# Will this change to a Trainium2 kernel pass its check?

The kernel runs 3 model parts in a row (eva02, sana, gemma270) on the 8 cores of one Trainium2 chip. It is written with Tile and Bass and kept as a source tree under src/, which a build step joins into one file. The check builds it, runs it in the instruction-level simulator with the race detector on, and compares the outputs with a reference. The source before the change passes.

## The change

~~~diff
--- a/src/common/exchange.py
+++ b/src/common/exchange.py
@@ -62,6 +62,10 @@
         m, s = self.m, self.m.nc.sync
         total = (CORES - 1) * ENGINES
         s.wait_ge(there, (s.partition_id() == 0) * total)
+        self.name_after(None, whole)
+    def name_after(self, mark, whole):
+        m, s = self.m, self.m.nc.sync
+        m.sp.wait(mark)
         s.clobber_nop([s.lower_ap(whole)])
         m.also[m.sp.mark(s.nop())] = [whole]
     def settle(self, *arrivals):
--- a/src/eva02/attend.py
+++ b/src/eva02/attend.py
@@ -1,6 +1,5 @@
 from concourse import mybir
-from src.common import warm
-from src.eva02 import peaks
+from src.eva02 import peaks, qkv
 OP = mybir.AluOpType
 ACT = mybir.ActivationFunctionType
 SUM_BANKS = {0: (4, 5), 1: (6, 7)}
@@ -61,9 +60,10 @@
         peaks.find(m, L, 0, tile, 2 * (tile % 3))
         if tile == 4:
             peaks.round_peaks(m, L, 0, 0)
-        if tile == 7:
-            peaks.move_peaks(m, L, 0, 0, 6)
-        warm.keep(m, 7, 1)
+        qkv.project_v(m, L, tile)
+    m.stream.done("e_qkv", L.v_done)
+    L.early_free = [L.v_done]
+    peaks.move_peaks(m, L, 0, 0, 6)
     peaks.score(m, L, 1, 0, 4)
     peaks.round_peaks(m, L, 0, 1)
     peaks.move_peaks(m, L, 0, 1, 7)
--- a/src/eva02/layer.py
+++ b/src/eva02/layer.py
@@ -34,20 +34,13 @@
     for n in "qk":
         rope.products(m, L, n, 0)
     norm_in.leave(m, L, 1, strided, [act, dve, act, dve])
-    qkv.project_v(m, L, 0)
     for n in "qk":
         rope.combine(m, L, n, 0)
-    qkv.project(m, L, "k", 1, cols)
-    qkv.keep_v(m, L, 0)
-    rope.products(m, L, "k", 1)
-    qkv.project(m, L, "q", 1, cols)
-    rope.combine(m, L, "k", 1)
-    rope.products(m, L, "q", 1)
-    qkv.project_v(m, L, 1)
-    m.stream.done("e_qkv", L.v_done)
-    L.early_free = [L.v_done]
-    rope.combine(m, L, "q", 1)
-    qkv.keep_v(m, L, 1)
+    for n in "kq":
+        qkv.project(m, L, n, 1, cols)
+        rope.products(m, L, n, 1)
+    for n in "kq":
+        rope.combine(m, L, n, 1)
 def rest(m, L, cols, rows, with_half):
     clear_old(m, L)
     marks = project.project(m, L, rows)
--- a/src/eva02/qkv.py
+++ b/src/eva02/qkv.py
@@ -1,6 +1,6 @@
 from concourse import mybir
 ACT = mybir.ActivationFunctionType
-BANKS = {("q", 0): 0, ("k", 0): 1, ("v", 0): 2, ("q", 1): 3, ("k", 1): 4, ("v", 1): 5}
+BANKS = {("q", 0): 0, ("k", 0): 1, ("q", 1): 3, ("k", 1): 4}
 def project(m, L, n, g, cols):
     bank = BANKS[n, g]
     w = m.stream.use("e_qkv", "qk".index(n))
@@ -13,23 +13,20 @@
     mark = m.act.mark(m.nc.scalar.activation(dst, m.psum.bank(bank), ACT.Identity, bias=cols.col(f"eva02_b_{n}", 0), scale=1.0))
     m.bank_free(mark, bank)
     L.raw_at[n, g] = mark
-def project_v(m, L, g):
-    bank = BANKS["v", g]
-    w = m.stream.use("e_qkv", 2)
-    m.bank_wait(bank)
-    for tile in range(4):
-        out = m.psum.bank(bank)[:, tile * 128 : (tile + 1) * 128]
-        at = g * 512 + tile * 128
-        for k in range(8):
-            m.pe.wait(L.hT_at[g][k])
-            inst = m.nc.tensor.matmul(out, L.hT[:, k, at : at + 128], w[:, k, :], start=k == 0, stop=k == 7)
+def project_v(m, L, tile):
+    bank, w = 6 + tile // 4, m.stream.use("e_qkv", 2)
+    if tile % 4 == 0:
+        m.bank_wait(bank)
+    out = m.psum.bank(bank)[:, (tile % 4) * 128 : (tile % 4 + 1) * 128]
+    for k in range(8):
+        inst = m.nc.tensor.matmul(out, L.hT[:, k, tile * 128 : (tile + 1) * 128], w[:, k, :], start=k == 0, stop=k == 7)
     L.v_done = m.pe.mark(inst)
-def keep_v(m, L, g):
-    bank = BANKS["v", g]
+    if tile % 4 == 3:
+        keep_v(m, L, tile // 4, bank)
+def keep_v(m, L, g, bank):
     m.act.wait(L.v_done, L.va_ones)
     src = m.psum.bank(bank).rearrange("p (t h e) -> p t h e", t=4, h=2)
     for h in range(2):
-        mark = m.act.mark(m.nc.scalar.copy(L.va[:, g * 4 : g * 4 + 4, h, 0:64], src[:, :, h, :]))
-    m.bank_free(mark, bank)
-    L.va_at = mark
+        L.va_at = m.act.mark(m.nc.scalar.copy(L.va[:, g * 4 : g * 4 + 4, h, 0:64], src[:, :, h, :]))
+    m.bank_free(L.va_at, bank)
 
--- a/src/gemma270/ffn.py
+++ b/src/gemma270/ffn.py
@@ -46,6 +46,7 @@
     done = dve.mark(v.tensor_copy(flat, m.psum.bank(7, 80)))
     m.bank_free(done, 7)
     got = m.exchange.spread("parts", L.parts, flat, [done], repeat="R p c -> S p R c")
+    L.parts_at = got
     dve.wait(got)
     for n in (4, 2):
         dve.wait(dve.mark(v.tensor_tensor(L.parts[:, 0:n, :], L.parts[:, 0:n, :], L.parts[:, n : 2 * n, :], OP.add)))
--- a/src/schedule.py
+++ b/src/schedule.py
@@ -13,12 +13,13 @@
 SANA_COLS = [("sana_g_a", 9), ("sana_b_a", 9), ("sana_g_m", 9), ("sana_b_m", 9), ("sana_b_q", 9), ("sana_b_mup", 12)]
 ROWS = [("eva02_b_gate", 0, 0), ("sana_b_o", 0, 1344), ("eva02_b_up", 32, 0), ("sana_b_mdown", 32, 1344)]
 ROWS += [("sana_b_k", 64, 0), ("sana_b_v", 64, 1152), ("eva02_b_o", 96, 0), ("eva02_b_down", 96, 1024)]
-def store(nc, out, sent, own):
-    for rows, target in order.halves(own, order.blocks(out[:, :])[0]):
-        nc.sync.dma_start(out=target, in_=rows)
+def store(nc, out, sent, own, a=0, b=64):
+    if b == 64:
+        for rows, target in order.halves(own, order.blocks(out[:, :])[0]):
+            nc.sync.dma_start(out=target, in_=rows)
     target = out[:, :].rearrange("(i s r) d -> i s r d", s=8, r=2)
     source = sent.rearrange("(s r i) d -> i s r d", s=8, r=2)
-    nc.sync.dma_start(out=target[:, 1:8], in_=source[:, 1:8], cond=nc.sync.partition_id() == 0)
+    nc.sync.dma_start(out=target[a:b, 1:8], in_=source[a:b, 1:8], cond=nc.sync.partition_id() == 0)
 def program(tc, ins, outs):
     nc = tc.nc
     y0_all = nc.dram_tensor("y0_all", [1024, 1024], outs[0].dtype)[:, :]
@@ -84,10 +85,12 @@
         there.append(m.exchange.to_first("y1", y1_all, S.y, [S.y_at]))
         gemma.attention(m, G, S.y_at)
         m.exchange.await_at_first(there[1], y1_all)
-    store(nc, outs[1], y1_all, S.y)
+    store(nc, outs[1], y1_all, S.y, 0, 32)
     with m.section("gemma270_rest"):
         m.preload("Gelu_apprx_tanh")
         gemma.rest(m, G)
+        m.exchange.name_after(G.parts_at, y1_all)
         m.exchange.settle()
+    store(nc, outs[1], y1_all, S.y, 32, 64)
     nc.sync.dma_start(out=outs[2][:, :], in_=G.rows[0:16, :])
 
~~~

## Review

The change moves the V projection of EVA02 into the attention score loop and splits the store of y1_all in two. Which files make up src/, and where are exchange, bank and wait helpers likely to be set?

~~~text
$ wc -l src/*
    1 src/NAME
  206 src/build.py
   57 src/common/arena.py
  113 src/common/consts.py
   21 src/common/dense.py
   68 src/common/exchange.py
   77 src/common/machine.py
   26 src/common/norm.py
    5 src/common/order.py
   56 src/common/stream.py
   39 src/common/turn.py
    6 src/common/warm.py
   91 src/eva02/attend.py
   10 src/eva02/config.py
   67 src/eva02/ffn.py
   36 src/eva02/hidden.py
   67 src/eva02/layer.py
   33 src/eva02/norm_in.py
   38 src/eva02/peaks.py
   60 src/eva02/plan.py
   36 src/eva02/project.py
   34 src/eva02/qkv.py
   25 src/eva02/rope.py
   46 src/eva02/tokens.py
   75 src/gemma270/attend.py
   10 src/gemma270/cache.py
    8 src/gemma270/config.py
   75 src/gemma270/ffn.py
   15 src/gemma270/layer.py
   70 src/gemma270/plan.py
   29 src/gemma270/project.py
   60 src/gemma270/qkv.py
   25 src/gemma270/rms.py
   15 src/gemma270/tables.py
   13 src/main.py
   13 src/sana/config.py
   58 src/sana/ffn.py
   24 src/sana/layer.py
   36 src/sana/mix.py
   15 src/sana/norm_in.py
   48 src/sana/plan.py
   28 src/sana/project.py
   49 src/sana/qkv.py
   92 src/schedule.py
 1976 total
~~~

The listing gave the files and their line counts, with exchange.py at 68 lines and machine.py at 77. What do the exchange functions await_at_first, settle and spread wait for, and which semaphores do they count?

~~~text
$ cat -n src/common/exchange.py | sed -n '1,68p'
1	from concourse.replica_groups import get_cc_xor_peer_info, get_hbm_peer
2	from src.common.arena import FP32, WIDTH
3	ARMS, CORES = 128, 8
4	ENGINES = 8
5	def route_to_first(logical):
6	    peer = get_cc_xor_peer_info(logical, logical % CORES)
7	    mask, kept = peer.peer_dma_mask, 0
8	    for bit in range(16):
9	        if mask >> bit & 1 and kept.bit_count() < ENGINES:
10	            kept |= 1 << bit
11	    assert kept.bit_count() == ENGINES
12	    return peer.peer_pid, peer.peer_routing_id, kept
13	class Exchange:
14	    PAIR_ENGINES = 16
15	    def __init__(self, m):
16	        self.m = m
17	        self.at = 0
18	        self.sent = {}
19	    def box(self, name, shape, dtype):
20	        n = WIDTH[dtype]
21	        for d in shape[1:]:
22	            n *= d
23	        t = self.m.sbuf.place(name, shape, dtype, "mail", self.at)
24	        self.at += -(-n // 32) * 32
25	        return t
26	    def semaphores(self, name):
27	        return self.m.tc.alloc_semaphore(f"{name}_there"), self.m.tc.alloc_semaphore(f"{name}_here")
28	    def spread(self, name, out, in_, after, **pattern):
29	        m = self.m
30	        there, here = self.semaphores(name)
31	        m.pool.wait(*after)
32	        m.nc.gpsimd.remote_dma_broadcast_einops(out, in_, remote_sem=there, local_sem=here, **pattern)
33	        self.sent[name] = (here, m.nc.gpsimd.remote_dma_broadcast_local_sem_inc, None)
34	        return (there, 16, None)
35	    def hello(self):
36	        out = self.box("hello", [128, 8, 2], FP32)
37	        return self.spread("hello", out, self.m.const["zero"][:, 0:2], [self.m.const["ones_at"]], repeat="R p c -> S p R c")
38	    def to_peer(self, name, out, in_, after):
39	        m, g = self.m, self.m.nc.gpsimd
40	        there, here = self.semaphores(name)
41	        m.pool.wait(*after)
42	        for arm in g.switch_core_id(n=ARMS):
43	            peer = get_hbm_peer(arm.pa)
44	            assert peer.peer_dma_mask.bit_count() == self.PAIR_ENGINES
45	            g.remote_dma(out, in_, there, here, peer.peer_pid, peer.peer_routing_id, peer.peer_dma_mask)
46	        self.sent[name] = (here, self.PAIR_ENGINES, None)
47	        return (there, self.PAIR_ENGINES, None)
48	    def to_first(self, name, whole, in_, after):
49	        m, g = self.m, self.m.nc.gpsimd
50	        there, here = self.semaphores(name)
51	        m.pool.wait(*after)
52	        for arm in g.switch_core_id(n=ARMS):
53	            rank = arm.logical % CORES
54	            if rank:
55	                g.remote_dma(whole[rank * 128 : (rank + 1) * 128, :], in_, there, here, *route_to_first(arm.logical))
56	            else:
57	                g.sem_inc(here, ENGINES)
58	        self.sent[name] = (here, ENGINES, None)
59	        m.named.append(whole)
60	        return there
61	    def await_at_first(self, there, whole):
62	        m, s = self.m, self.m.nc.sync
63	        total = (CORES - 1) * ENGINES
64	        s.wait_ge(there, (s.partition_id() == 0) * total)
65	        s.clobber_nop([s.lower_ap(whole)])
66	        m.also[m.sp.mark(s.nop())] = [whole]
67	    def settle(self, *arrivals):
68	        self.m.pool.wait(*self.sent.values(), *arrivals)
~~~

The listing placed the shared helpers in src/common, so machine.py likely holds the marks and the bank bookkeeping. How do mark, wait, bank_wait and bank_free work, and what does the also table do?

~~~text
$ cat -n src/common/machine.py | sed -n '1,77p'
1	from contextlib import contextmanager
2	from concourse import mybir
3	from src.common import arena
4	class Lane:
5	    def __init__(self, tc, engine, name):
6	        self.e = engine
7	        self.sem = tc.alloc_semaphore(f"{name}_count")
8	        self.n, self.seen, self.section = 0, {}, None
9	    def enter(self, section):
10	        self.n, self.section = 0, section
11	        self.seen = {k: v for k, v in self.seen.items() if k[1] is None}
12	    def mark(self, inst):
13	        inst.then_inc(self.sem, 1)
14	        self.n += 1
15	        return (self.sem, self.n, self.section)
16	    @property
17	    def so_far(self):
18	        return (self.sem, self.n, self.section)
19	    def wait(self, *marks):
20	        for m in marks:
21	            if isinstance(m, list):
22	                self.wait(*m)
23	            elif m is not None and m[2] in (None, self.section):
24	                sem, value, section = m
25	                key = (id(sem), section)
26	                if self.seen.get(key, 0) < value:
27	                    self.e.wait_ge(sem, value)
28	                    self.seen[key] = value
29	class Batch:
30	    def __init__(self, tc, name):
31	        self.sem = tc.alloc_semaphore(name)
32	        self.n = 0
33	    def add(self, lane, out, in_):
34	        lane.e.dma_start(out=out, in_=in_).then_inc(self.sem, 16)
35	        self.n += 16
36	    @property
37	    def all(self):
38	        return (self.sem, self.n, None)
39	class Machine:
40	    def __init__(self, tc, ins):
41	        nc = tc.nc
42	        self.tc, self.nc, self.ins = tc, nc, ins
43	        self.pe = Lane(tc, nc.tensor, "pe")
44	        self.act = Lane(tc, nc.scalar, "act")
45	        self.dve = Lane(tc, nc.vector, "dve")
46	        self.pool = Lane(tc, nc.gpsimd, "pool")
47	        self.sp = Lane(tc, nc.sync, "sp")
48	        self.lanes = (self.pe, self.act, self.dve, self.pool, self.sp)
49	        self.sbuf = arena.Sbuf(nc)
50	        self.psum = arena.Psum(nc)
51	        self.const = {}
52	        self.stream = None
53	        self.exchange = None
54	    @contextmanager
55	    def section(self, name):
56	        done = {}
57	        for lane in self.lanes:
58	            lane.enter(name)
59	        self.psum.free = [None] * 8
60	        before = {i.name for i in self.nc.all_instructions()}
61	        with self.tc.tile_critical(name=name, done=done):
62	            self.also, self.named = {}, []
63	            yield self
64	            body = [i for i in self.nc.all_instructions() if i.name not in before]
65	            mine = [*self.sbuf.touched(body), self.psum.t[:], *self.named]
66	            for lane in self.lanes[:4]:
67	                if lane.n:
68	                    done[(lane.sem, lane.n)] = mine
69	            for (sem, value, _), tensors in self.also.items():
70	                done[(sem, value)] = tensors
71	    def preload(self, function):
72	        self.nc.scalar.preload_act_table(getattr(mybir.ActivationFunctionType, function))
73	    def bank_wait(self, bank):
74	        self.pe.wait(self.psum.free[bank])
75	    def bank_free(self, mark, *banks):
76	        for b in banks:
77	            self.psum.free[b] = mark
~~~

The listing gave schedule.py 92 lines. What is the order of the sections, and where do the exchanges stand?

~~~text
$ cat -n src/schedule.py | sed -n '1,80p'
1	from src.common import consts, order
2	from src.common.arena import Shelf
3	from src.common.exchange import Exchange
4	from src.common.machine import Machine
5	from src.common.stream import Stream
6	from src.eva02 import attend, layer as eva02, project, tokens
7	from src.eva02.plan import Plan as EvaPlan, loads as eva_loads
8	from src.gemma270 import cache, layer as gemma, tables as gemma_tables
9	from src.gemma270.plan import Plan as GemmaPlan, cols as gemma_cols, load_cache, loads as gemma_loads
10	from src.sana import layer as sana, norm_in
11	from src.sana.plan import Plan as SanaPlan, loads as sana_loads
12	EVA_COLS = [("eva02_g_m", 8), ("eva02_b_m", 8), ("eva02_g_hid", 11), ("eva02_b_hid", 11), ("eva02_b_q", 1), ("eva02_b_k", 1), ("eva02_b_v", 1)]
13	SANA_COLS = [("sana_g_a", 9), ("sana_b_a", 9), ("sana_g_m", 9), ("sana_b_m", 9), ("sana_b_q", 9), ("sana_b_mup", 12)]
14	ROWS = [("eva02_b_gate", 0, 0), ("sana_b_o", 0, 1344), ("eva02_b_up", 32, 0), ("sana_b_mdown", 32, 1344)]
15	ROWS += [("sana_b_k", 64, 0), ("sana_b_v", 64, 1152), ("eva02_b_o", 96, 0), ("eva02_b_down", 96, 1024)]
16	def store(nc, out, sent, own):
17	    for rows, target in order.halves(own, order.blocks(out[:, :])[0]):
18	        nc.sync.dma_start(out=target, in_=rows)
19	    target = out[:, :].rearrange("(i s r) d -> i s r d", s=8, r=2)
20	    source = sent.rearrange("(s r i) d -> i s r d", s=8, r=2)
21	    nc.sync.dma_start(out=target[:, 1:8], in_=source[:, 1:8], cond=nc.sync.partition_id() == 0)
22	def program(tc, ins, outs):
23	    nc = tc.nc
24	    y0_all = nc.dram_tensor("y0_all", [1024, 1024], outs[0].dtype)[:, :]
25	    y1_all = nc.dram_tensor("y1_all", [1024, 1152], outs[0].dtype)[:, :]
26	    m = Machine(tc, ins)
27	    m.stream, m.exchange = Stream(m), Exchange(m)
28	    m.stream.plan(eva_loads(ins) + sana_loads(ins) + gemma_loads(ins))
29	    E = EvaPlan(m)
30	    S = SanaPlan(m, E.y)
31	    G = GemmaPlan(m, S.y)
32	    shelf = Shelf(m.sbuf, "c", "const")
33	    consts.place(m, shelf)
34	    cols = consts.Columns(m, shelf, "e", EVA_COLS)
35	    scols = consts.Columns(m, shelf, "s", SANA_COLS)
36	    gcols = consts.Columns(m, shelf, "g", gemma_cols())
37	    rows = consts.Rows(m, shelf, 2496)
38	    strided = consts.Strided(m, shelf, "eva02_g_a", "eva02_b_a")
39	    with m.section("eva02"):
40	        consts.load(m, m.act)
41	        tokens.load_trig(m, E)
42	        tokens.load_all(m, E)
43	        consts.build(m)
44	        for x in (cols, scols, gcols):
45	            x.clear()
46	        strided.load(m.act)
47	        cols.load(m.act)
48	        eva02.begin(m, E)
49	        eva02.fill(m, E)
50	        tokens.tables(m, E)
51	        strided.widen()
52	        cols.turn(3)
53	        eva02.projections(m, E, cols, strided)
54	        hello = m.exchange.hello()
55	        attend.run(m, E, cols, rows.clear)
56	        m.preload("Silu")
57	        m.stream.issue(upto=m.stream.loads[14].name)
58	        m.sp.wait(hello)
59	        load_cache(m, G, "k", E.early_free)
60	        tokens.load_own(m, E)
61	        rows.load(m.sp, ROWS)
62	        scols.load(m.sp)
63	        gcols.load(m.sp)
64	        project.trade(m, E)
65	        scols.turn(3)
66	        gcols.turn(4)
67	        eva02.rest(m, E, cols, rows, lambda half, mark: norm_in.moments(m, S, half, mark))
68	        load_cache(m, G, "v", [E.recv_at])
69	        m.stream.issue(upto="s_up0")
70	        there = [m.exchange.to_first("y0", y0_all, E.y, E.y_at)]
71	    with m.section("sana"):
72	        m.preload("Gelu_apprx_tanh")
73	        def while_state_travels(i):
74	            if i == 3:
75	                return gemma_tables.build(m, G, gcols)
76	            for n in range(3 * i, 3 * i + 3 + (i == 2)):
77	                cache.turn_keys(m, G, n, 4 + n % 3, m.dve)
78	        sana.run(m, S, scols, rows, while_state_travels)
79	        m.stream.issue()
80	        m.exchange.await_at_first(there[0], y0_all)
~~~

The listing gave attend.py of eva02 91 lines. Which PSUM banks do the score loop, the sums and the peaks use, and where is L.va read?

~~~text
$ cat -n src/eva02/attend.py | sed -n '1,80p'
1	from concourse import mybir
2	from src.common import warm
3	from src.eva02 import peaks
4	OP = mybir.AluOpType
5	ACT = mybir.ActivationFunctionType
6	SUM_BANKS = {0: (4, 5), 1: (6, 7)}
7	def scores(m, L, step):
8	    h, tile = divmod(step, 8)
9	    pair = 2 * (step % 2)
10	    for half in range(2):
11	        m.pe.wait(L.row_at[h, half])
12	        m.bank_wait(pair + half)
13	        lhs = L.arm["k"][:, h, tile * 128 : (tile + 1) * 128]
14	        inst = m.nc.tensor.matmul(m.psum.bank(pair + half), lhs, L.arm["q"][:, h, half * 512 : half * 512 + 512], start=True, stop=True)
15	    m.act.wait(m.pe.mark(inst), L.p_free[step % 3])
16	    src = m.psum.banks(pair, 2).rearrange("p a b -> p (a b)")
17	    mark = m.act.mark(m.nc.scalar.activation(L.p[:, step % 3, :], src, ACT.Exp, bias=m.const["zero"][:, 0:1], scale=0.125))
18	    m.bank_free(mark, pair, pair + 1)
19	    L.p_at[step % 3] = mark
20	def values(m, L, step):
21	    h, tile = divmod(step, 8)
22	    m.pe.wait(L.p_at[step % 3], L.va_at)
23	    for q in range(8):
24	        bank = SUM_BANKS[h][q // 4]
25	        first = tile == 0 and q % 4 == 0
26	        if first:
27	            m.bank_wait(bank)
28	        out = m.psum.bank(bank)[:, (q % 4) * 65 : (q % 4) * 65 + 65]
29	        lhs = L.p[:, step % 3, q * 128 : (q + 1) * 128]
30	        inst = m.nc.tensor.matmul(out, lhs, L.va[:, tile, h, 0:65], start=first, stop=tile == 7, skip_group_check=True)
31	    L.p_free[step % 3] = m.pe.mark(inst)
32	def divide(m, L, h):
33	    v, dve = m.nc.vector, m.dve
34	    dve.wait(L.p_free[(h * 8 + 7) % 3])
35	    for half in range(2):
36	        bank = SUM_BANKS[h][half]
37	        src = m.psum.bank(bank, 260).rearrange("p (q e) -> p q e", e=65)
38	        over = L.over[:, h, half * 4 : half * 4 + 4]
39	        dve.wait(dve.mark(v.reciprocal(over, src[:, :, 64])))
40	        dst = L.mix[:, half * 4 : half * 4 + 4, h * 64 : h * 64 + 64]
41	        L.mix_at[h, half] = dve.mark(v.tensor_tensor(dst, src[:, :, 0:64], over.unsqueeze(2).to_broadcast([128, 4, 64]), OP.mult))
42	        m.bank_free(L.mix_at[h, half], bank)
43	def turn_mix(m, L, cols):
44	    L.mixT_at = []
45	    for half, lane in ((0, m.act), (1, m.dve)):
46	        m.pe.wait(L.mix_at[0, half], L.mix_at[1, half])
47	        m.bank_wait(half)
48	        ps = m.psum.half_words(half, 512)
49	        for i in range(4):
50	            inst = m.nc.tensor.transpose(ps[:, i * 128 : (i + 1) * 128], L.mix[:, half * 4 + i, :], m.const["eye"])
51	        lane.wait(m.pe.mark(inst))
52	        dst, bias = L.mixT[:, half * 512 : half * 512 + 512], cols.col("eva02_b_v", 0)
53	        if lane is m.act:
54	            inst = m.nc.scalar.activation(dst, ps, ACT.Identity, bias=bias, scale=1.0)
55	        else:
56	            inst = m.nc.vector.tensor_scalar(dst, ps, bias, None, OP.add)
57	        L.mixT_at.append(lane.mark(inst))
58	        m.bank_free(L.mixT_at[-1], half)
59	def run(m, L, cols, after_rows):
60	    for tile in range(8):
61	        peaks.find(m, L, 0, tile, 2 * (tile % 3))
62	        if tile == 4:
63	            peaks.round_peaks(m, L, 0, 0)
64	        if tile == 7:
65	            peaks.move_peaks(m, L, 0, 0, 6)
66	        warm.keep(m, 7, 1)
67	    peaks.score(m, L, 1, 0, 4)
68	    peaks.round_peaks(m, L, 0, 1)
69	    peaks.move_peaks(m, L, 0, 1, 7)
70	    peaks.reduce(m, L, 1, 0, 4, False)
71	    after_rows()
72	    scores(m, L, 0)
73	    scores(m, L, 1)
74	    peaks.find(m, L, 1, 1, 6, False)
75	    for step in range(16):
76	        values(m, L, step)
77	        if step < 6:
78	            scores(m, L, step + 2)
79	            peaks.find(m, L, 1, step + 2, 6, False)
80	        elif step == 6:
~~~

The attend.py lines showed SUM_BANKS 4 to 7, scores on banks 0 to 3, a loop with find at bank 2*(tile%3), move_peaks on bank 6 at tile 7 and warm.keep on bank 7. Which banks do the peaks functions write, and what do they wait for?

~~~text
$ cat -n src/eva02/peaks.py | sed -n '1,38p'
1	from concourse import mybir
2	OP = mybir.AluOpType
3	ROW = (64, 0)
4	def score(m, L, h, tile, pair):
5	    q, k = L.arm["q"], L.arm["k"]
6	    for half in range(2):
7	        m.pe.wait(L.arm_at["q", tile // 4], L.arm_at["k", half])
8	        m.bank_wait(pair + half)
9	        rhs = k[:, h, half * 512 : half * 512 + 512]
10	        inst = m.nc.tensor.matmul(m.psum.bank(pair + half), q[:, h, tile * 128 : (tile + 1) * 128], rhs, start=True, stop=True)
11	        L.scored[h, tile, half] = m.pe.mark(inst)
12	def reduce(m, L, h, tile, pair, whole):
13	    for half in range(1 if whole else 2):
14	        m.dve.wait(L.scored[h, tile, 1 if whole else half])
15	        src = m.psum.banks(pair, 2).rearrange("p a b -> p (a b)") if whole else m.psum.bank(pair + half)
16	        mark = m.dve.mark(m.nc.vector.tensor_reduce(L.peak[:, h, tile, half : half + 1], src, mybir.AxisListType.X, OP.max))
17	        m.bank_free(mark, *((pair, pair + 1) if whole else (pair + half,)))
18	    L.peak_at[h, tile] = mark
19	def find(m, L, h, tile, pair, whole=True):
20	    score(m, L, h, tile, pair)
21	    reduce(m, L, h, tile, pair, whole)
22	def round_peaks(m, L, h, half):
23	    four = slice(half * 4, half * 4 + 4)
24	    m.dve.wait(L.peak_at[h, half * 4 + 3])
25	    first, second = L.peak[:, h, four, 0], L.peak[:, h, four, h]
26	    L.rounded[h, half] = m.dve.mark(m.nc.vector.tensor_tensor(L.peak16[:, h, four], first, second, OP.max))
27	def move_peaks(m, L, h, half, bank):
28	    m.pe.wait(L.rounded[h, half])
29	    m.bank_wait(bank)
30	    row = slice(ROW[h], ROW[h] + 1)
31	    for i in range(4):
32	        out = m.psum.bank(bank)[row, i * 128 : (i + 1) * 128]
33	        t = half * 4 + i
34	        inst = m.nc.tensor.matmul(out, L.peak16[:, h, t : t + 1], m.const["eye"], start=True, stop=True)
35	    m.act.wait(m.pe.mark(inst), L.arm_filled)
36	    mark = m.act.mark(m.nc.scalar.copy(L.arm["q"][row, h, half * 512 : half * 512 + 512], m.psum.bank(bank)[row, :]))
37	    m.bank_free(mark, bank)
38	    L.row_at[h, half] = mark
~~~

The lines so far showed banks 6 and 7 unclaimed by the whole find pairs. The machine.py lines showed that marks are per lane and per section, and that a wait is dropped when the mark's section is neither None nor the lane's. Does qkv.py wait for L.hT_at and L.va_ones in the projections that precede the V projection?

~~~text
$ cat -n src/eva02/qkv.py | sed -n '1,35p'
1	from concourse import mybir
2	ACT = mybir.ActivationFunctionType
3	BANKS = {("q", 0): 0, ("k", 0): 1, ("v", 0): 2, ("q", 1): 3, ("k", 1): 4, ("v", 1): 5}
4	def project(m, L, n, g, cols):
5	    bank = BANKS[n, g]
6	    w = m.stream.use("e_qkv", "qk".index(n))
7	    m.bank_wait(bank)
8	    for k in range(8):
9	        m.pe.wait(L.hT_at[g][k])
10	        inst = m.nc.tensor.matmul(m.psum.bank(bank), w[:, k, :], L.hT[:, k, g * 512 : (g + 1) * 512], start=k == 0, stop=k == 7)
11	    m.act.wait(m.pe.mark(inst), cols.ready)
12	    dst = L.raw[n][:, g * 512 : (g + 1) * 512]
13	    mark = m.act.mark(m.nc.scalar.activation(dst, m.psum.bank(bank), ACT.Identity, bias=cols.col(f"eva02_b_{n}", 0), scale=1.0))
14	    m.bank_free(mark, bank)
15	    L.raw_at[n, g] = mark
16	def project_v(m, L, g):
17	    bank = BANKS["v", g]
18	    w = m.stream.use("e_qkv", 2)
19	    m.bank_wait(bank)
20	    for tile in range(4):
21	        out = m.psum.bank(bank)[:, tile * 128 : (tile + 1) * 128]
22	        at = g * 512 + tile * 128
23	        for k in range(8):
24	            m.pe.wait(L.hT_at[g][k])
25	            inst = m.nc.tensor.matmul(out, L.hT[:, k, at : at + 128], w[:, k, :], start=k == 0, stop=k == 7)
26	    L.v_done = m.pe.mark(inst)
27	def keep_v(m, L, g):
28	    bank = BANKS["v", g]
29	    m.act.wait(L.v_done, L.va_ones)
30	    src = m.psum.bank(bank).rearrange("p (t h e) -> p t h e", t=4, h=2)
31	    for h in range(2):
32	        mark = m.act.mark(m.nc.scalar.copy(L.va[:, g * 4 : g * 4 + 4, h, 0:64], src[:, :, h, :]))
33	    m.bank_free(mark, bank)
34	    L.va_at = mark
~~~

Where does plan.py of eva02 place each tile?

~~~text
$ cat -n src/eva02/plan.py | sed -n '1,60p'
1	from src.common.arena import BF16, FP32, Shelf
2	from src.eva02 import config as C
3	from src.common.stream import Load
4	class Plan:
5	    def __init__(self, m):
6	        s, place = m.sbuf, m.sbuf.place
7	        self.x = place("e_x", [128, 8, C.D], BF16, "early", 0)
8	        self.hT = place("e_hT", [128, C.KT, C.TOKENS], BF16, "early", 16384)
9	        w = Shelf(s, "e", "work")
10	        self.cosT = w.put("cosT", [128, C.TOKENS], BF16)
11	        self.sinT = w.put("sinT", [128, C.TOKENS], BF16)
12	        self.raw = {"q": w.put("qb", [128, C.TOKENS], BF16), "k": w.put("kb", [128, C.TOKENS], BF16)}
13	        self.t1 = w.put("t1", [128, 2, 512], BF16)
14	        self.t2 = w.put("t2", [128, 2, 512], BF16)
15	        self.arm = {"q": w.put("qa", [128, 2, C.TOKENS], BF16), "k": w.put("ka", [128, 2, C.TOKENS], BF16)}
16	        self.va = w.put("va", [128, 8, 2, 66], BF16)
17	        self.p = w.put("p", [128, 3, C.TOKENS], BF16)
18	        self.peak = w.put("peak", [128, 2, 8, 2], FP32)
19	        self.peak16 = w.put("peak16", [128, 2, 8], BF16)
20	        self.over = w.put("over", [128, 2, 8], FP32)
21	        self.mix = w.put("mix", [128, 8, 128], BF16)
22	        self.trig = w.put("trig", [128, 2, 8, 32], BF16)
23	        self.xstats = w.put("xstats", [128, 8, 2, 6], FP32)
24	        self.mv = w.put("mv", [128, 8, 2], FP32)
25	        self.rstd = w.put("rstd", [128, 8], FP32)
26	        self.mixT = place("e_mixT", [128, C.TOKENS], BF16, "work", 38368)
27	        self.own = place("e_own", [128, C.D], BF16, "work", 40416)
28	        self.recv = m.exchange.box("e_recv", [128, 8, 128], BF16)
29	        f = Shelf(s, "f", "work")
30	        self.x1 = f.put("x1", [128, C.D], FP32)
31	        self.z = f.put("z", [128, C.D], BF16)
32	        self.zT = [f.put("zT", [128, C.KT, 128], BF16), m.exchange.box("f_zT_peer", [128, C.KT, 128], BF16)]
33	        self.silu = f.put("silu", [128, 2, C.CHUNK], FP32)
34	        self.hid = f.put("hid", [128, 2, C.HID], FP32)
35	        self.zh = f.put("zh", [128, 2, C.HID], BF16)
36	        self.y = f.put("y", [128, C.D], BF16)
37	        self.zhT = f.put("zhT", [128, 2, C.HID_KT, 128], BF16)
38	        self.part = f.put("part", [128, C.D], BF16)
39	        self.stats = [f.put(f"stats{g}", [128, C.HID_CHUNKS, 6], FP32) for g in range(2)]
40	        self.half = f.put("half", [128, 2, 2], FP32)
41	        self.both = f.put("both", [128, 2, 4], FP32)
42	        self.hrstd = f.put("hrstd", [128, 2], FP32)
43	        self.half_peer = [m.exchange.box(f"f_half_peer{g}", [128, 2], FP32) for g in range(2)]
44	        self.part_peer = m.exchange.box("f_part_peer", [128, C.D], BF16)
45	        self.ffn_shelf = f
46	def ktiles(w, a, b):
47	    return w[:, a:b].rearrange("(k p) n -> p k n", p=128)
48	def loads(ins):
49	    w = {k: ins["eva02_w_" + k] for k in ("q", "k", "v", "o", "gate", "up", "down")}
50	    out = [Load("e_qkv", [(i * 1024, [128, 8, 128], w[n].rearrange("(p k) n -> p k n", k=8)) for i, n in enumerate("qkv")])]
51	    for i, (a, b) in enumerate(((0, 3), (3, 6), (6, 8))):
52	        out.append(Load(f"e_o{i}", [(0, [128, b - a, C.D], ktiles(w["o"][a * 128 : b * 128, :], 0, C.D))]))
53	    for c in range(C.HID_CHUNKS):
54	        for n in ("gate", "up"):
55	            out.append(Load(f"e_{n}{c}", [(0, [128, C.KT, C.CHUNK], ktiles(w[n], c * C.CHUNK, (c + 1) * C.CHUNK))]))
56	    for i in range(3):
57	        out.append(Load(f"e_down{i}", [(0, [128, 3, C.D], ktiles(w["down"][i * 384 : (i + 1) * 384, :], 0, C.D))]))
58	    tail = [(0, [128, 1, C.D], ktiles(w["down"][1152:1280, :], 0, C.D)), (C.D, [128, 1, C.D], ktiles(w["down"][C.HID - 128 :, :], 0, C.D))]
59	    out.append(Load("e_down3", tail))
60	    return out
~~~

The plan lines showed e_hT at bytes 16384 to 32768 of region early. Which region and offset does GemmaPlan give its tiles, and does any share bytes with S.y, which the late store now reads?

~~~text
$ cat -n src/gemma270/plan.py | sed -n '1,70p'
1	from src.common.arena import BF16, FP32, Shelf
2	from src.common.machine import Batch
3	from src.common.stream import Load
4	from src.gemma270 import config as C
5	class Plan:
6	    def __init__(self, m, y1):
7	        self.y1 = y1
8	        s = m.sbuf
9	        self.k = s.place("g_k", [128, C.SEQS, C.TILES, 2, 128], BF16, "early", 0)
10	        self.v = s.place("g_v", [128, C.SEQS, C.TILES, 2, 128], BF16, "early", 17408)
11	        w = Shelf(s, "g", "work", 35840)
12	        self.one_plus = w.put("one_plus", [128, 20], FP32)
13	        self.gain = w.put("gain", [128, 5, 2], FP32)
14	        self.rot = w.put("rot", [128, 2, 5, 2], FP32)
15	        self.xT = w.put("xT", [128, C.KT, 2], FP32)
16	        self.sq = w.put("sq", [128, 80], FP32)
17	        self.rstd = w.put("rstd", [128, 5], FP32)
18	        self.diag = w.put("diag", [128, 6, 16], FP32)
19	        self.tmp = w.put("tmp", [128, 80], FP32)
20	        self.h = w.put("h", [128, C.KT, 2], BF16)
21	        self.xsq = w.put("xsq", [128, C.KT, 10], FP32)
22	        self.qkv = w.put("qkv", [128, 12, 2], FP32)
23	        self.a = w.put("a", [128, 5, 2, 2], FP32)
24	        self.b = w.put("b", [128, 5, 2, 2], FP32)
25	        self.q16 = w.put("q16", [128, 2, 2, 4], BF16)
26	        self.k16 = w.put("k16", [128, 2, 2], BF16)
27	        self.s = w.put("s", [128, 2, C.TILES + 1, 4], FP32)
28	        self.p = w.put("p", [128, 2, C.TILES + 1, 4], BF16)
29	        self.peak = w.put("peak", [128, 8], BF16)
30	        self.diag16 = w.put("diag16", [128, 8], BF16)
31	        self.top = w.put("top", [128, 8], FP32)
32	        self.sums = w.put("sums", [128, 8], FP32)
33	        self.fresh = w.put("fresh", [128, 2, 2, 4], FP32)
34	        self.mix = w.put("mix", [128, 8, 2], BF16)
35	        self.y = w.put("y", [128, C.KT, 2], FP32)
36	        self.xm = w.put("xm", [128, C.KT, 2], FP32)
37	        self.h2 = w.put("h2", [128, C.KT, C.TOKENS], BF16)
38	        self.gelu = w.put("gelu", [128, 2, C.TOKENS], FP32)
39	        self.hid = w.put("hid", [128, 2, C.TOKENS], BF16)
40	        self.part = w.put("part", [128, C.KT, C.TOKENS], FP32)
41	        self.fin = w.put("fin", [128, C.KT, C.TOKENS], FP32)
42	        self.out16 = w.put("out16", [128, C.KT, C.TOKENS], BF16)
43	        self.rows = w.put("rows", [128, C.D], BF16)
44	        self.all = m.exchange.box("g_all", [128, 8, C.KT, 2], FP32)
45	        self.parts = m.exchange.box("g_parts", [128, 8, C.KT * C.TOKENS], FP32)
46	def cols():
47	    n = lambda x: "gemma270_" + x
48	    return [(n("g_a"), 5), (n("g_a2"), 5), (n("g_m"), 5), (n("g_m2"), 5), (n("g_qn"), 2), (n("g_kn"), 2), (n("cos"), 1), (n("sin"), 1)]
49	def ktiles(w, a, b, rows=None):
50	    lo, hi = rows or (0, w.shape[0])
51	    return w[lo:hi, a:b].rearrange("(k p) n -> p k n", p=128)
52	def loads(ins):
53	    w = {k: ins["gemma270_w_" + k] for k in ("q", "k", "v", "o", "gate", "up", "down")}
54	    return [
55	        Load("g_q0", [(0, [128, 5, 640], ktiles(w["q"], 0, 640))]),
56	        Load("g_q1k", [(0, [128, 5, 384], ktiles(w["q"], 640, 1024)), (1920, [128, 5, 256], ktiles(w["k"], 0, 256))]),
57	        Load("g_vg", [(0, [128, 5, 256], ktiles(w["v"], 0, 256)), (1280, [128, 5, 256], ktiles(w["gate"], 0, 256))]),
58	        Load("g_o0", [(0, [128, 5, 640], ktiles(w["o"], 0, 640, (0, 640)))]),
59	        Load("g_o1d", [(0, [128, 3, 640], ktiles(w["o"], 0, 640, (640, 1024))), (1920, [128, 2, 640], ktiles(w["down"], 0, 640))]),
60	        Load("g_up", [(0, [128, 5, 256], ktiles(w["up"], 0, 256))]),
61	    ]
62	def load_cache(m, L, which, after):
63	    m.sp.wait(*after)
64	    L.kv_at = getattr(L, "kv_at", {})
65	    for n, dst in ((which, getattr(L, which)),):
66	        for b in range(C.SEQS):
67	            batch = Batch(m.tc, f"cache_{n}{b}")
68	            src = m.ins[f"gemma270_{n}_past"][b, 0].rearrange("(t p) (f e) -> p t f e", p=128, f=2)
69	            batch.add(m.sp, dst[:, b, :, :, :].rearrange("p t f e -> p t (f e)"), src.rearrange("p t f e -> p t (f e)"))
70	            L.kv_at[n, b] = batch.all
~~~

The schedule.py lines showed S.y passed to GemmaPlan, and the diff shows it stored as own. Where does the Sana plan place S.y, and which bytes of the work region does it hold?

~~~text
$ cat -n src/sana/plan.py | sed -n '1,48p'
1	from src.common.arena import BF16, FP32, Shelf, region_start
2	from src.common.stream import Load
3	from src.sana import config as C
4	Y0_AT = 27904
5	class Plan:
6	    def __init__(self, m, y0):
7	        self.y0 = y0
8	        assert y0.tensor.manual_sbuf_range[0] == region_start("work") + Y0_AT
9	        w = Shelf(m.sbuf, "s", "work")
10	        self.z = w.put("z", [128, C.D], BF16)
11	        self.hT = w.put("hT", [128, C.KT, 128], BF16)
12	        self.x1 = w.put("x1", [128, C.D], FP32)
13	        self.mix = w.put("mix", [128, C.D], BF16)
14	        self.mixT = w.put("mixT", [128, C.KT, 128], BF16)
15	        self.part = w.put("part", [128, 8 * C.SHARE], FP32)
16	        self.total = w.put("total", [128, C.SHARE], BF16)
17	        self.den = w.put("den", [128, 4, C.GROUPS], FP32)
18	        self.shelf = w
19	        mark = w.at + 1024
20	        w2 = Shelf(m.sbuf, "s", "work", mark)
21	        self.k = w2.put("k", [128, C.D], BF16)
22	        self.v = w2.put("v", [128, C.HEADS, C.WITH_SUM], BF16)
23	        self.qT = w2.put("qT", [128, C.KT, 128], BF16)
24	        assert w2.at <= Y0_AT, w2.at
25	        w3 = Shelf(m.sbuf, "s", "work", mark)
26	        self.hidT = w3.put("hidT", [128, 2, C.HID_KT, 128], BF16)
27	        self.y = w3.put("y", [128, C.D], BF16)
28	        self.sent = w3.put("sent", [128, C.D], BF16)
29	        assert w3.at <= Y0_AT, w3.at
30	        self.hT_peer = m.exchange.box("s_hT_peer", [128, C.KT, 128], BF16)
31	        self.part_peer = m.exchange.box("s_part_peer", [128, C.D], BF16)
32	        self.shares = m.exchange.box("s_shares", [128, 8, C.SHARE], FP32)
33	        self.state = m.exchange.box("s_state", [128, 8 * C.SHARE], BF16)
34	def ktiles(w, a, b):
35	    return w[:, a:b].rearrange("(k p) n -> p k n", p=128)
36	def loads(ins):
37	    w = {k: ins["sana_w_" + k] for k in ("q", "k", "v", "o", "mup", "mdown")}
38	    out = []
39	    for n in "kvqo":
40	        for c in range(C.CHUNKS):
41	            out.append(Load(f"s_{n}{c}", [(0, [128, C.KT, C.CHUNK], ktiles(w[n], c * C.CHUNK, (c + 1) * C.CHUNK))]))
42	    for c, (a, b) in enumerate(C.UP):
43	        out.append(Load(f"s_up{c}", [(0, [128, C.KT, b - a], ktiles(w["mup"], a, b))]))
44	    for i in range(3):
45	        out.append(Load(f"s_down{i}", [(0, [128, 3, C.D], ktiles(w["mdown"][i * 384 : (i + 1) * 384, :], 0, C.D))]))
46	    tail = [(0, [128, 2, C.D], ktiles(w["mdown"][1152:1408, :], 0, C.D)), (2 * C.D, [128, 1, C.D], ktiles(w["mdown"][C.HID - 128 :, :], 0, C.D))]
47	    out.append(Load("s_down3", tail))
48	    return out
~~~

The plan lines closed the S.y bytes: sana/plan.py bounds S.y below work offset 27904 and the g tiles of the work region start at 35840. Which pages of docs describe tile_critical and its done map?

~~~text
$ grep -rnE 'tile_critical|critical section|done=' docs
(library or docs, not printed)
~~~

The grep pointed to docs/trainium-docs/programming-models/02-tile.md lines 118 to 160 for the section with done. What does Tile guarantee about a semaphore shared by sections and a wait inside a section?

~~~text
$ cat -n docs/trainium-docs/programming-models/02-tile.md | sed -n '114,172p'
(library or docs, not printed)
~~~

The 02-tile.md lines said that, for a section with done=, Tile's count of a listed semaphore runs on until the context closes, that a body instruction is held for prior work on whatever tensors it touches, and that a remote DMA in the body is held for prior work on every tensor of the body.

## Verdict

1. The V projection moves into the find loop on banks 6 and 7, and the y1 store is split around gemma270_rest.
2. Banks: find takes pairs 0, 2, 4 (attend.py 61). project_v keeps bank_wait. keep_v frees 6 and 7 before move_peaks waits (peaks.py 29).
3. Dropped hT waits: PE already waits for each k of both groups in project (qkv.py 9). values waits for L.va_at (attend.py 22), set last by group 1.
4. g_k (early 0) overlaps e_hT (16384), but load_cache waits for early_free, now set inside attend.run, which schedule.py calls before line 59.
5. S.y lies below work offset 27904 (sana/plan.py 29) and g tiles start at 35840, so the late store reads unchanged bytes.
6. y1_all: the sync wait of await_at_first precedes both stores. name_after lists y1_all at a real sync mark; Tile counts listed semaphores cumulatively (02-tile.md). Its clobber, which names y1_all on sync, waits for the first store. The parts send may wait for that store too, which precedes gemma270_rest in the program and follows the wait for the y1 sends, so likely no cycle. parts_there is waited on by dve and sync.
7. The heaviest risk is step 6; it likely costs time only. It passes.

Forecast: passes.

## The check

~~~text
tile_stack_eva02_sana_gemma270.py: 42 modules, 1811 lines
Relative error of output 0 in the simulator: 4.703e-03
Relative error of output 1 in the simulator: 4.272e-03
Relative error of output 2 in the simulator: 5.644e-03
1 passed
~~~

## What the pass rests on

The kernel passed, with relative errors of 4.703e-03, 4.272e-03 and 5.644e-03. The candidate is the bank_free at the end of keep_v, the guard between ACT reads of banks 6 and 7 and later PE writes. Does the library say whether the race detector works from semaphore order or from simulated time?

~~~text
$ grep -rnE 'RaceCondition|vector clock|happens.before|race detect' lib/concourse
(library or docs, not printed)
~~~

Does the changed qkv.py hold bank_free at the end of keep_v on a line that occurs once?

~~~text
$ grep -rnE 'bank_free|va_at|v_done' src/eva02
src/eva02/tokens.py:46:        m.bank_free(L.trig_ready, bank, bank + 1)
src/eva02/project.py:25:        m.bank_free(done, half)
src/eva02/rope.py:24:    m.bank_free([a, b], bank)
src/eva02/peaks.py:17:        m.bank_free(mark, *((pair, pair + 1) if whole else (pair + half,)))
src/eva02/peaks.py:37:    m.bank_free(mark, bank)
src/eva02/ffn.py:23:        m.bank_free(act, banks[0])
src/eva02/ffn.py:26:        m.bank_free(done, banks[1])
src/eva02/ffn.py:55:        m.bank_free(sent[-1], base + half)
src/eva02/ffn.py:66:        m.bank_free(L.y_at[-1], base + half)
src/eva02/attend.py:17:    m.bank_free(mark, pair, pair + 1)
src/eva02/attend.py:21:    m.pe.wait(L.p_at[step % 3], L.va_at)
src/eva02/attend.py:41:        m.bank_free(L.mix_at[h, half], bank)
src/eva02/attend.py:57:        m.bank_free(L.mixT_at[-1], half)
src/eva02/attend.py:64:    m.stream.done("e_qkv", L.v_done)
src/eva02/attend.py:65:    L.early_free = [L.v_done]
src/eva02/qkv.py:14:    m.bank_free(mark, bank)
src/eva02/qkv.py:23:    L.v_done = m.pe.mark(inst)
src/eva02/qkv.py:27:    m.act.wait(L.v_done, L.va_ones)
src/eva02/qkv.py:30:        L.va_at = m.act.mark(m.nc.scalar.copy(L.va[:, g * 4 : g * 4 + 4, h, 0:64], src[:, :, h, :]))
src/eva02/qkv.py:31:    m.bank_free(L.va_at, bank)
~~~

The grep in lib pointed to race_detector.pyi lines 41 to 53 and to bass_interp.py, which speaks of sender clocks, so the detector likely works from proven order. The source lines showed the free at qkv.py line 31 once. The question is whether the run stops as a data race when that free is gone.

keep_v ends with bank_free at qkv.py line 31. That mark makes the bank_wait in move_peaks, peaks.py line 29, wait for the ACT copies of V out of banks 6 and 7. Without it, both banks keep the older mark from the transposes, which PE has already waited for. PE then writes row 64 of bank 6, attend.py line 66, while no wait proves that ACT has finished reading the bank. The other PE waits on that path come from DVE, which waits for no ACT copy of V. The run should stop with a data race.

~~~diff
--- a/src/eva02/qkv.py
+++ b/src/eva02/qkv.py
@@ -28,5 +28,5 @@
     src = m.psum.bank(bank).rearrange("p (t h e) -> p t h e", t=4, h=2)
     for h in range(2):
         L.va_at = m.act.mark(m.nc.scalar.copy(L.va[:, g * 4 : g * 4 + 4, h, 0:64], src[:, :, h, :]))
-    m.bank_free(L.va_at, bank)
+    pass
 
~~~

The build should pass, and the run should stop with a RaceCondition between the PE writes of move_peaks into bank 6 and the ACT copies of keep_v from that bank, likely on several workers.

~~~text
tile_stack_eva02_sana_gemma270.py: 42 modules, 1811 lines
E   concourse.bass_interp.WorkerRaceCondition: Worker process crashed during simulation: 1 (exit code 1), 2 (exit code 1), 3 (exit code 1), 4 (exit code 1), 5 (exit code 1), 6 (exit code 1), 7 (exit code 1), 8 (exit code 1)
E   Worker 1 raised bass_rust.PsumBankConflict: PSUM bank conflict (core 0): PE WRITE(banks) and the earlier Activation READ(banks) both use PSUM bank 6, partitions 64-95, and nothing orders them: the earlier instruction is Activation instruction #46 and engine PE is only synchronized with Activation instructions through #44. Two engines may not access one 2048-byte PSUM bank within the same 32-partition quadrant at the same time, reads included and whether or not their bytes overlap (here partitions 0-127 on Activation and 64-64 on PE): the bank is one single-ported RAM per partition and the hardware does not arbitrate. On trn2 the NEFF runs to completion and NRT reports TRAINIUM_NC_ERROR_TYPE_PSUM_COLLISION (NRT_EXEC_COMPLETED_WITH_ERR, code 1004), a colliding read can return corrupted data and a colliding Activation or DVE write is mostly dropped; measured for every pairing of a PE write, an Activation read or write and a DVE read or write in one block, clean across quadrants and across banks. Order the two with a semaphore wait, or put them on different banks. (neuron-cc's schedu
E   Prior Instruction I-614 : ACT TensorCopy out=[dt.bfloat16@timed_kernel/e_va_105_set+66:[[1056, 128], [132, 4], [1, 64]]] in=[dt.float32@banks_set+3136:[[4096, 128], [128, 4], [1, 64]]]  update:S[act_count]++1 layer=timed_kernel
E   Current Instruction I-673 :  PE Matmult wait:S[dve_count]>=62 out=[dt.float32@banks_set+265216:[[4096, 1], [1, 128]]] in=[dt.bfloat16@timed_kernel/c_pair_191_set:[[256, 128], [1, 128]], dt.bfloat16@timed_kernel/e_peak16_108_set:[[16, 128], [1, 1]]] start_tensor_calc=True stop_tensor_calc=True tile_size=(128, 32) tile_position=(0, 64)  layer=timed_kernel
E   Prior READ AP: PhysicalAccessPattern(ap=[[4096, 128], [128, 4], [1, 64]], offset=3136, dtype=dt.float32, dynamic_ap_info=None, memref='banks', memsetref='banks_set', shape_register=None, bass_ap=None)
E   Current WRITE AP: PhysicalAccessPattern(ap=[[4096, 1], [1, 128]], offset=265216, dtype=dt.float32, dynamic_ap_info=None, memref='banks', memsetref='banks_set', shape_register=None, bass_ap=None)
E   Prior Instruction Traceback:
E     File "test_sim_stack_eva02_sana_gemma270.py", line 1161, in test_tile_stack_eva02_sana_gemma270
E       _rtest()
E     File "test_sim_stack_eva02_sana_gemma270.py", line 867, in test_tile_stack_eva02_sana_gemma270
E       _ret = tile_stack_eva02_sana_gemma270_kernel(tc, ins, outs)
E     File "src/main.py:13, in tile_stack_eva02_sana_gemma270_kernel
E       schedule__program(tc, ins, outs)
E     File "src/schedule.py:56, in schedule__program
E       eva02_attend__run(m, E, cols, rows.clear)
E     File "src/eva02/attend.py:63, in eva02_attend__run
E       eva02_qkv__project_v(m, L, tile)
E     File "src/eva02/qkv.py:25, in eva02_qkv__project_v
E       eva02_qkv__keep_v(m, L, tile // 4, bank)
E     File "src/eva02/qkv.py:30, in eva02_qkv__keep_v
E       L.va_at = m.act.mark(m.nc.scalar.copy(L.va[:, g * 4 : g * 4 + 4, h, 0:64], src[:, :, h, :]))
E   Current Instruction Traceback:
E     File "test_sim_stack_eva02_sana_gemma270.py", line 1161, in test_tile_stack_eva02_sana_gemma270
E       _rtest()
E     File "test_sim_stack_eva02_sana_gemma270.py", line 867, in test_tile_stack_eva02_sana_gemma270
E       _ret = tile_stack_eva02_sana_gemma270_kernel(tc, ins, outs)
E     File "src/main.py:13, in tile_stack_eva02_sana_gemma270_kernel
E       schedule__program(tc, ins, outs)
E     File "src/schedule.py:56, in schedule__program
E       eva02_attend__run(m, E, cols, rows.clear)
E     File "src/eva02/attend.py:66, in eva02_attend__run
E       eva02_peaks__move_peaks(m, L, 0, 0, 6)
E     File "src/eva02/peaks.py:34, in eva02_peaks__move_peaks
E       inst = m.nc.tensor.matmul(out, L.peak16[:, h, t : t + 1], m.const["eye"], start=True, stop=True)
E   (The other workers' errors are in this exception's `raised`, and on stderr.)
1 failed
~~~

## Why

In the changed kernel, which passed, keep_v copies V out of PSUM banks 6 and 7 on ACT, and bank_free (src/eva02/qkv.py line 31) records the last copy's act_count mark for each bank. The bank_wait in move_peaks (src/eva02/peaks.py line 29) then holds PE until that mark. With line 31 removed, the run failed with PsumBankConflict on bank 6: PE was synchronized with ACT only through instruction #44, while the read was #46. The dve_count wait on the matmul did not order the two. The runs do not isolate bank 7, the later setting of early_free, or the split store of y1_all with name_after.

In these runs, PE's reuse of a bank that keep_v had read held with the copy's mark recorded by bank_free, and failed on bank 6 with that record removed.

Read before the verdict: src/common/exchange.py:1-68, src/common/machine.py:1-77, src/schedule.py:1-80, src/eva02/attend.py:1-80, src/eva02/peaks.py:1-38, src/eva02/qkv.py:1-35, src/eva02/plan.py:1-60, src/gemma270/plan.py:1-70, src/sana/plan.py:1-48, docs/trainium-docs/programming-models/02-tile.md:114-172.
